# Will this change to a Trainium2 kernel pass its check?

The kernel runs 3 model parts in a row (pe, gru, lumina) on the 8 cores of one Trainium2 chip. It is written with Tile and Bass and kept as a source tree under src/, which a build step joins into one file. The check builds it, runs it in the instruction-level simulator with the race detector on, and compares the outputs with a reference. The source before the change passes.

## The change

~~~diff
--- a/src/common/banks.py
+++ b/src/common/banks.py
@@ -49,9 +49,9 @@
     ("warm_wo2", (5,), "l_wo", "l_wo", ()),
     ("down_late", (5,), "l_wo", "l_wo", ("warm_wo2",)),
     ("shift2", (6,), "l_wo", "l_wo", ("part",)),
+    ("rows0_late", (7,), "l_wo", "l_wo", ("sum",)),
     ("gate", (0, 2, 3, 5), "l_ff", "l_ff", ()),
     ("gated", (1, 6, 4, 7), "l_ff", "l_ff", ()),
-    ("rows0_late", (7,), "l_ff", "l_ff", ("gated",)),
     ("part2", (0, 1, 2, 6), "l_down", "l_down", ()),
     ("sum2", (3, 4), "l_down", "l_down", ()),
     ("rows2", (5, 7, 0, 1), "l_down", "l_down", ("part2",)),
--- a/src/common/results.py
+++ b/src/common/results.py
@@ -21,10 +21,13 @@
             key, n = f"{self.name}_{i}", src.shape[0]
             k.pool.after(line, mark)
             dst = self.buf[:, :, :, :].rearrange("i c b d -> (i c b) d").rearrange("(c r) d -> c r d", c=CORES)
-            k.x.send(key, dst[:, at * SLOTS : at * SLOTS + n], src, repeat="R p f -> S R p f")
+            k.x.send(key, dst[:, at * SLOTS : at * SLOTS + n], src, apart=True, repeat="R p f -> S R p f")
             self.keys.append(key)
         self.by_owner = True
         self.sent(k)
+    def off(self, k, line):
+        for key in self.keys:
+            k.x.off(line, key)
     def arrived(self, k, line):
         for key in self.keys:
             k.x.arrived(line, key)
--- a/src/lumina/mlp.py
+++ b/src/lumina/mlp.py
@@ -17,14 +17,12 @@
                 inst = nc.tensor.matmul(out, lhsT=w[:, c, j * P : (j + 1) * P], rhs=sb.l_sh2[:, c : c + 1], start=(c == 0), stop=(c == KC - 1))
     k.dve.after(k.pe, k.pe.mark(inst))
     return k.dve.mark(nc.vector.tensor_copy(sb.l_bgu[:, :], ps))
-def hidden(k, shifted, between):
+def hidden(k, shifted, past):
     nc, sb = k.nc, k.sb
     hid, half = {}, PARTS[0].stop
     root = sb.l_rsall[:, :, :].rearrange("p r t -> p (r t)")
     k.act.after(k.dve, shifted)
     k.dve.after(k.dve, shifted)
-    for line in (k.act, k.dve):
-        k.pe.after(line, line.n)
     def products(w, ps, j, chunks):
         for c in chunks:
             inst = nc.tensor.matmul(ps, lhsT=w[:, c, j * P : (j + 1) * P], rhs=sb.l_h2all[:, :, c], start=(c == 0), stop=(c == KC - 1), skip_group_check=True)
@@ -33,8 +31,8 @@
     k.x.arrived(k.pe, "h2a")
     for j, gate, up in pairs:
         products(sb.l_w_gate, gate, j, range(half))
-        if j == HC - 1:
-            k.pe.after(*between())
+        if j == HC // 2:
+            k.pe.after(*past)
         products(sb.l_w_up, up, j, range(half))
     k.x.arrived(k.pe, "h2b")
     k.x.arrived(k.dve, "root")
@@ -50,9 +48,9 @@
         bias = sb.l_bgu[:, HC + j : HC + j + 1]
         hid[j] = k.dve.mark(nc.vector.scalar_tensor_tensor(out=sb.l_hid[:, j], in0=u, scalar=bias, in1=sg, op0=ALU.add, op1=ALU.mult))
     return hid
-def run(k, x2_mark, shifted, between, follow):
+def run(k, x2_mark, shifted, past, follow):
     nc, sb = k.nc, k.sb
-    hid = hidden(k, shifted, between)
+    hid = hidden(k, shifted, past)
     k.send_free = k.x.so_far()
     k.stream.wait(k.pe, "l_down")
     spreads = []
--- a/src/schedule.py
+++ b/src/schedule.py
@@ -48,29 +48,30 @@
     with passage(k, "heads", plan.HEADS_USE):
         lumina.weigh_heads(k, turns, v, early, lambda: mlp.output_chunk(k, y, 7, seventh.ps, seventh.mark))
     shifted = []
+    sixth = mlp.LateChunk(k, 6, banks.of("down_late"), [(k.dve, k.dve.n)])
     def send_early():
         free = (k.act, k.act.n), (k.dve, k.dve.n)
         mark = early.rows()
         shifted.append(mlp_of_lumina.shift_columns(k, free))
+        sixth.some(16)
         k.x.arrived(k.pool, "att1")
         k.x.to_first([y1.pieces(k, (0, sb.g_y1[0:64, 0], mark))])
-    def last_rows():
-        wide, narrow = mlp.late_rows(k, y, banks.of("rows0_late"))
-        tables.use(k, tables.SILU)
-        k.x.arrived(k.pool, "h2b")
-        y0_last.spread(k, (0, sb.pe_y0n[:, 0, 768:1024], (k.act, wide)), (8, sb.pe_y0n[0:32, 1, 768:1024], (k.act, narrow)))
-        return k.act, narrow
     def send_rows(part, rows, *ready):
         k.x.to_first([y2[part].pieces(k, (0, rows, *ready))])
         y2[part].sent(k)
     with passage(k, "end", plan.END_USE, (y0, y1), (y0_last, *y2)):
-        sixth = mlp.LateChunk(k, 6, banks.of("down_late"))
         x2 = lumina.middle(k, x, send_early, sixth.some)
         mlp.output_chunk(k, y, 6, sixth.ps, sixth.mark)
+        wide, narrow = mlp.late_rows(k, y, banks.of("rows0_late"))
+        warm(k, banks.of("warm_wo2"), 5)
+        tables.use(k, tables.SILU)
+        k.x.arrived(k.pool, "h2b")
+        y0_last.spread(k, (0, sb.pe_y0n[:, 0, 768:1024], (k.act, wide)), (8, sb.pe_y0n[0:32, 1, 768:1024], (k.act, narrow)))
         for out in (y0, y1):
             out.arrived(k, k.sp)
         k.x.arrived(k.sp, "h2b")
-        mlp_of_lumina.run(k, x2, shifted[0], last_rows, send_rows)
+        mlp_of_lumina.run(k, x2, shifted[0], (k.act, narrow), send_rows)
+        y0_last.off(k, k.pool)
         k.x.departed(k.pool, k.x.so_far())
     y0.store(k, k.outs[0], slice(0, 768), (k.nc.sync,) * 2)
     y1.store(k, k.outs[1])
~~~

## Review

The change moves the row of rows0_late to another stage, the point where late rows are computed, and the send of y0_last. What does src/schedule.py show about the order of calls around the "end" passage before the change?

~~~text
$ cat -n src/schedule.py | sed -n '1,80p'
1	from concourse import mybir
2	from src.common import banks, tables
3	from src.common.results import Rows
4	from src.common.sections import passage
5	from src.common.warm import warm
6	from src.gru import layer as gru
7	from src.gru.output import rows as rows_of
8	from src.lumina import enter, fold, plan, project
9	from src.lumina import layer as lumina
10	from src.lumina import mlp as mlp_of_lumina
11	from src.pe import layer as pe
12	from src.pe import mlp
13	def run(k):
14	    with k.tc.manual_schedule(engines={mybir.EngineType.SP}):
15	        stages(k)
16	def stages(k):
17	    sb = k.sb
18	    y0, y0_last, y1 = Rows(k, "y0", 10, 768), Rows(k, "y0_last", 10, 256), Rows(k, "y1", 6, 768)
19	    y2 = [Rows(k, "y2a", 2, 768), Rows(k, "y2b", 2, 768)]
20	    with passage(k, "trunk", plan.trunk_use(sb.rows), (), (y0, y1)):
21	        y, entry, angles = pe.run(k)
22	        angles.spread(k)
23	        ones, folded, y0_rows = enter.blank(k), fold.Fold(k), mlp.RowsOf(k, y, banks.of("rows0"))
24	        weights = lumina.Late(k)
25	        g, late = gru.run(k, entry, weights.beside, folded, angles.make)
26	        x, free = enter.norm_and_send(k, g, late, lambda: y0_rows.turn(range(3)))
27	        weights.behind()
28	        folded.scale()
29	        folded.weights()
30	        last = rows_of(k, sb.l_xT[:, 0:6], (k.dve, x), banks.of("rows1_late"), sb.g_y1[:, 1], k.act)
31	        y0_rows.turn(range(3, 6))
32	        wide, narrow = y0_rows.copy(slice(0, 768))
33	        for line, mark in free:
34	            k.pe.after(line, mark)
35	        project.seed(k, folded, (0,))
36	        seventh = mlp.LateChunk(k, 7, banks.of("down_last"), [(k.act, last)])
37	        seventh.some(20)
38	        k.pe.after(k.act, narrow)
39	        project.seed(k, folded, (1,))
40	        enter.blank_rows(k)
41	        k.x.arrived(k.pool, "nall")
42	        wide_rows, narrow_rows = (0, sb.pe_y0n[:, 0, 0:768], (k.act, wide)), (8, sb.pe_y0n[0:32, 1, 0:768], (k.act, narrow))
43	        k.x.to_first([y0.pieces(k, wide_rows, narrow_rows), y1.pieces(k, (4, sb.g_y1[0:32, 1], (k.act, last)))])
44	        for out in (y0, y1):
45	            out.sent(k)
46	        turns, v = project.run(k, folded, angles.mark, ones, seventh.some)
47	    early = gru.Early(k, g)
48	    with passage(k, "heads", plan.HEADS_USE):
49	        lumina.weigh_heads(k, turns, v, early, lambda: mlp.output_chunk(k, y, 7, seventh.ps, seventh.mark))
50	    shifted = []
51	    def send_early():
52	        free = (k.act, k.act.n), (k.dve, k.dve.n)
53	        mark = early.rows()
54	        shifted.append(mlp_of_lumina.shift_columns(k, free))
55	        k.x.arrived(k.pool, "att1")
56	        k.x.to_first([y1.pieces(k, (0, sb.g_y1[0:64, 0], mark))])
57	    def last_rows():
58	        wide, narrow = mlp.late_rows(k, y, banks.of("rows0_late"))
59	        tables.use(k, tables.SILU)
60	        k.x.arrived(k.pool, "h2b")
61	        y0_last.spread(k, (0, sb.pe_y0n[:, 0, 768:1024], (k.act, wide)), (8, sb.pe_y0n[0:32, 1, 768:1024], (k.act, narrow)))
62	        return k.act, narrow
63	    def send_rows(part, rows, *ready):
64	        k.x.to_first([y2[part].pieces(k, (0, rows, *ready))])
65	        y2[part].sent(k)
66	    with passage(k, "end", plan.END_USE, (y0, y1), (y0_last, *y2)):
67	        sixth = mlp.LateChunk(k, 6, banks.of("down_late"))
68	        x2 = lumina.middle(k, x, send_early, sixth.some)
69	        mlp.output_chunk(k, y, 6, sixth.ps, sixth.mark)
70	        for out in (y0, y1):
71	            out.arrived(k, k.sp)
72	        k.x.arrived(k.sp, "h2b")
73	        mlp_of_lumina.run(k, x2, shifted[0], last_rows, send_rows)
74	        k.x.departed(k.pool, k.x.so_far())
75	    y0.store(k, k.outs[0], slice(0, 768), (k.nc.sync,) * 2)
76	    y1.store(k, k.outs[1])
77	    with passage(k, "wide", (), (y0_last,)):
78	        y0_last.arrived(k, k.sp)
79	    y0_last.store(k, k.outs[0], slice(768, 1024))
80	    with passage(k, "first", (), y2[:1]):
~~~

src/schedule.py shows last_rows ran inside mlp_of_lumina.run at line 73, after sixth and output_chunk; warm is already imported on line 5. What do banks.py lines declare for phases l_wo and l_ff?

~~~text
$ cat -n src/common/banks.py | sed -n '1,80p'
1	from src.common.stages import STAGES
2	ROWS = (
3	    ("tile", (0, 1), "start", "qkv", ()),
4	    ("q", (2,), "start", "qkv", ()),
5	    ("k", (3,), "start", "qkv", ()),
6	    ("pair", (4, 5), "start", "qkv", ()),
7	    ("v", (6,), "start", "qkv", ()),
8	    ("spare", (7,), "start", "qkv", ()),
9	    ("max", (0, 1, 2), "att", "att", ()),
10	    ("max_first", (1, 2, 3, 4), "att", "att", ("max",)),
11	    ("score", (3, 4, 5), "att", "att", ("max_first",)),
12	    ("out", (6, 7), "att", "att", ()),
13	    ("own", (1, 2), "att", "att", ("max", "max_first")),
14	    ("wo0", (0,), "att", "att", ("max",)),
15	    ("norm0", (1, 2), "att", "att", ("max", "max_first", "own")),
16	    ("wo1", (0,), "wo", "wo", ()),
17	    ("norm1", (1, 2), "wo", "wo", ()),
18	    ("up0", (3, 4, 0, 1), "wo", "up", ("wo1", "norm1")),
19	    ("wo2", (5,), "wo", "wo", ()),
20	    ("norm2", (6, 7), "wo", "wo", ()),
21	    ("up", (2, 5, 6, 7), "up", "up", ()),
22	    ("down", (0, 1, 2, 3), "down", "down", ()),
23	    ("rows0", (4, 7), "gru_out", "gru_out", ()),
24	    ("gate_rx", (0, 1), "gru", "gru", ()),
25	    ("gate_z", (2, 3), "gru", "gru", ()),
26	    ("gate_h", (4,), "gru", "gru", ()),
27	    ("state", (5, 6), "down", "gru", ()),
28	    ("warm_gru", (7,), "gru", "gru", ()),
29	    ("shift", (7, 3), "gru", "gru", ("gate_z", "warm_gru")),
30	    ("angles", (1,), "gru", "gru", ("gate_rx",)),
31	    ("late", (1, 3), "gru", "gru_out", ("gate_rx", "gate_z", "shift", "angles")),
32	    ("norm_x", (0, 2), "gru_out", "l_in", ()),
33	    ("rows1_late", (5,), "gru_out", "l_in", ()),
34	    ("down_last", (5,), "l_in", "l_qkv", ("rows1_late",)),
35	    ("warm_in", (3,), "l_in", "l_in", ()),
36	    ("pack", (0, 1, 2), "l_qkv", "l_qkv", ()),
37	    ("mean", (3, 4), "l_qkv", "l_qkv", ()),
38	    ("l_v", (6, 7), "l_qkv", "l_qkv", ()),
39	    ("l_score", (0, 1, 2), "l_att", "l_att", ()),
40	    ("l_max", (3, 4, 6), "l_att", "l_att", ()),
41	    ("l_out", (3, 4, 5), "l_att", "l_att", ("l_max",)),
42	    ("l_row", (7, 2), "l_att", "l_att", ("l_score",)),
43	    ("warm_att", (7,), "l_att", "l_att", ("l_row",)),
44	    ("early", (7,), "l_att", "l_att", ("l_row", "warm_att")),
45	    ("part", (0, 1, 2, 6), "l_wo", "l_wo", ()),
46	    ("sum", (7, 0), "l_wo", "l_wo", ("part",)),
47	    ("rows1_early", (2,), "l_wo", "l_wo", ("part",)),
48	    ("l_norm", (3, 4), "l_wo", "l_wo", ()),
49	    ("warm_wo2", (5,), "l_wo", "l_wo", ()),
50	    ("down_late", (5,), "l_wo", "l_wo", ("warm_wo2",)),
51	    ("shift2", (6,), "l_wo", "l_wo", ("part",)),
52	    ("gate", (0, 2, 3, 5), "l_ff", "l_ff", ()),
53	    ("gated", (1, 6, 4, 7), "l_ff", "l_ff", ()),
54	    ("rows0_late", (7,), "l_ff", "l_ff", ("gated",)),
55	    ("part2", (0, 1, 2, 6), "l_down", "l_down", ()),
56	    ("sum2", (3, 4), "l_down", "l_down", ()),
57	    ("rows2", (5, 7, 0, 1), "l_down", "l_down", ("part2",)),
58	)
59	def checked(rows):
60	    stage, table = STAGES.index, {}
61	    for i, (name, banks, first, last, _) in enumerate(rows):
62	        for other, others, a, b, _ in rows[:i]:
63	            meet = stage(first) <= stage(b) and stage(a) <= stage(last) and set(banks) & set(others)
64	            assert not meet or other in rows[i][4], (other, name)
65	        table[name] = banks
66	    return table
67	TABLE = checked(ROWS)
68	def of(name):
69	    banks = TABLE[name]
70	    return banks[0] if len(banks) == 1 else banks
~~~

The banks table gives sum banks 7 and 0, and down_late bank 5 shared with warm_wo2. The diff now builds LateChunk with a fourth argument and calls some(16) early. What does output_chunk in src/pe/mlp.py do on each engine, and where does LateChunk begin?

~~~text
$ cat -n src/pe/mlp.py | sed -n '1,80p'
1	from src.common import banks, vectors
2	from src.common.names import ACT, ALU, P
3	from src.pe.config import FIRST, HIDDEN, KC, OWN
4	from src.pe.plan import DN_COLS
5	HC = HIDDEN // P
6	BANKS, BANKS_FIRST, BANKS_DOWN = banks.of("up"), banks.of("up0"), banks.of("down")
7	NOW = DN_COLS // P
8	def gelu(k, j, cols, ps):
9	    return k.nc.scalar.activation(out=k.sb.pe_hid[:, j, cols], in_=ps, func=ACT.Gelu_apprx_tanh, bias=vectors.col(k, "pe_b_up", j), scale=1.0)
10	def product(k, j, c, out, rhs, start):
11	    if j % 4 == 0 and c == 0:
12	        k.stream.wait(k.pe, f"w_up{j // 4}")
13	    w = k.sb.w_up[:, j // 4, c, (j % 4) * P : (j % 4 + 1) * P]
14	    return k.nc.tensor.matmul(out, lhsT=w, rhs=rhs[:, c], start=start, stop=(c == KC - 1), skip_group_check=True)
15	def first_outs(k, part):
16	    ps, each = k.sb.bank(BANKS_FIRST[part]), HC // 4
17	    return [(each * part + i, ps[:, i * FIRST : (i + 1) * FIRST]) for i in range(each)]
18	def first_part(k, part, ready):
19	    for pair in ready:
20	        k.pe.after(*pair)
21	    for i, (j, out) in enumerate(first_outs(k, part)):
22	        for c in range(KC):
23	            inst = product(k, j, c, out, k.sb.pe_h2a, i + c == 0)
24	    return k.pe.mark(inst)
25	def up(k, ready, parts):
26	    nc, sb = k.nc, k.sb
27	    act, early = {}, [(part, *out) for part in range(4) for out in first_outs(k, part)]
28	    def take_early():
29	        part, j, out = early.pop(0)
30	        k.act.after(k.pe, parts[part])
31	        gelu(k, j, slice(0, FIRST), out)
32	    for _ in range(HC // 4):
33	        take_early()
34	    k.pe.after(*ready)
35	    for j in range(HC):
36	        ps = sb.bank(BANKS[j % 4])[:, 0 : OWN - FIRST]
37	        k.pe.after(k.act, act.get(j - 4))
38	        for c in range(KC):
39	            inst = product(k, j, c, ps, sb.pe_h2, c == 0)
40	        k.act.after(k.pe, k.pe.mark(inst))
41	        act[j] = k.act.mark(gelu(k, j, slice(FIRST, OWN), ps))
42	        if early:
43	            take_early()
44	        if j % 4 == 3:
45	            k.up_done[j // 4] = k.pe.n
46	    return act
47	def move_residual(k, mark, cols):
48	    k.pool.after(k.dve, mark)
49	    bias = k.sb.v_bdls[:, :].unsqueeze(2).broadcast_to([P, KC, cols.stop - cols.start])
50	    k.x2_moved = k.pool.mark(k.nc.gpsimd.tensor_add(k.sb.pe_x2[:, :, cols], k.sb.pe_x2e[:, :, cols], bias))
51	def output_chunk(k, y, m, ps, mark):
52	    k.dve.after(k.pe, mark)
53	    y[m] = k.dve.mark(
54	        k.nc.vector.scalar_tensor_tensor(
55	            out=k.sb.pe_y0[:, m], in0=ps, scalar=vectors.col(k, "pe_ls_m", m), in1=k.sb.pe_x2[:, m], op0=ALU.mult, op1=ALU.add
56	        )
57	    )
58	def down(k, act, follow):
59	    nc, sb = k.nc, k.sb
60	    y = {}
61	    k.dve.after(k.pool, k.x2_moved)
62	    for m in range(NOW):
63	        ps = sb.bank(BANKS_DOWN[m % 4])[:, 0:OWN]
64	        k.pe.after(k.act, act[HC // 2])
65	        k.pe.after(k.dve, y.get(m - 4))
66	        for j in range(HC):
67	            if m == 0:
68	                k.pe.after(k.act, act[j])
69	                if j % 4 == 0:
70	                    k.stream.wait(k.pe, f"w_dn{j // 4}")
71	            inst = nc.tensor.matmul(ps, lhsT=sb.w_dn[:, j, m * P : (m + 1) * P], rhs=sb.pe_hid[:, j], start=(j == 0), stop=(j == HC - 1))
72	        output_chunk(k, y, m, ps, k.pe.mark(inst))
73	        follow(m, y[m])
74	    k.down_done = k.pe.n
75	    return y
76	class LateChunk:
77	    def __init__(self, k, m, bank, free=()):
78	        self.k, self.free, self.next = k, free, 0
79	        self.ps, self.cols = k.sb.bank(bank)[:, 0:OWN], slice((m - NOW) * P, (m - NOW + 1) * P)
80	    def some(self, count=HC):
~~~

The first part of src/pe/mlp.py showed that output_chunk reads the chunk bank on DVE after the PE mark (lines 51 to 57), and LateChunk begins at line 76. What do some() and late_rows wait on and write?

~~~text
$ cat -n src/pe/mlp.py | sed -n '76,140p'
76	class LateChunk:
77	    def __init__(self, k, m, bank, free=()):
78	        self.k, self.free, self.next = k, free, 0
79	        self.ps, self.cols = k.sb.bank(bank)[:, 0:OWN], slice((m - NOW) * P, (m - NOW + 1) * P)
80	    def some(self, count=HC):
81	        k = self.k
82	        if not self.next:
83	            k.stream.wait(k.pe, "w_dn_last")
84	            for pair in self.free:
85	                k.pe.after(*pair)
86	        for j in range(self.next, min(self.next + count, HC)):
87	            inst = k.nc.tensor.matmul(self.ps, lhsT=k.sb.w_dn_last[:, j, self.cols], rhs=k.sb.pe_hid[:, j], start=(j == 0), stop=(j == HC - 1), skip_group_check=True)
88	        self.next += count
89	        if self.next >= HC:
90	            self.mark = k.pe.mark(inst)
91	class RowsOf:
92	    def __init__(self, k, y, banks):
93	        self.k, self.y = k, y
94	        self.a, self.b = k.sb.bank_bf(banks[0]), k.sb.bank_bf(banks[1])[0:32]
95	    def turn(self, chunks):
96	        k, sb = self.k, self.k.sb
97	        for m in chunks:
98	            k.pe.after(k.dve, self.y[m])
99	            k.nc.tensor.transpose(self.a[:, m * P : (m + 1) * P], sb.pe_y0[:, m, 0:P], sb.k_ident[:, :])
100	            inst = k.nc.tensor.transpose(self.b[:, m * P : (m + 1) * P], sb.pe_y0[:, m, P:OWN], sb.k_ident[:, :])
101	        self.turned = k.pe.mark(inst)
102	    def copy(self, cols):
103	        k, sb = self.k, self.k.sb
104	        k.act.after(k.pe, self.turned)
105	        wide = k.act.mark(k.nc.scalar.copy(sb.pe_y0n[:, 0, cols], self.a[:, cols]))
106	        return wide, k.act.mark(k.nc.scalar.copy(sb.pe_y0n[0:32, 1, cols], self.b[:, cols]))
107	def late_rows(k, y, bank):
108	    nc, sb, n = k.nc, k.sb, (KC - NOW) * P
109	    a, b, cols = sb.bank_bf(bank)[:, 0:n], sb.bank_bf(bank)[0:32, n : 2 * n], slice(NOW * P, KC * P)
110	    for m in range(NOW, KC):
111	        k.pe.after(k.dve, y[m])
112	        at = slice((m - NOW) * P, (m - NOW + 1) * P)
113	        nc.tensor.transpose(a[:, at], sb.pe_y0[:, m, 0:P], sb.k_ident[:, :])
114	        inst = nc.tensor.transpose(b[:, at], sb.pe_y0[:, m, P:OWN], sb.k_ident[:, :])
115	    k.act.after(k.pe, k.pe.mark(inst))
116	    wide = k.act.mark(nc.scalar.copy(sb.pe_y0n[:, 0, cols], a))
117	    return wide, k.act.mark(nc.scalar.copy(sb.pe_y0n[0:32, 1, cols], b))
~~~

The middle stage is called with send_early, which the diff changes, and sixth.some, whose object it builds with a list of waits; schedule.py line 9 imports it from src/lumina/layer.py. Where are send_early and sixth.some passed on from there?

~~~text
$ cat -n src/lumina/layer.py | sed -n '1,60p'
1	from src.lumina import attention, enter, load, output
2	def prefetch_early(k):
3	    for key, out, in_ in load.output_weights(k):
4	        k.stream.push(key, out, in_, [(k.pe, k.up_done[7])])
5	class Late:
6	    def __init__(self, k):
7	        self.k, self.free, self.loads = k, [(k.pe, k.down_done)], load.mlp_weights(k)
8	    def beside(self):
9	        for key, pieces in self.loads[:2]:
10	            self.k.stream.pieces(key, pieces, self.free, 4)
11	    def behind(self):
12	        self.k.x.off(self.k.sp, "nall")
13	        for key, pieces in self.loads[2:]:
14	            self.k.stream.pieces(key, pieces, self.free, 4)
15	class Angles:
16	    def __init__(self, k):
17	        self.batch, self.mark = enter.load_angles(k), None
18	    def spread(self, k):
19	        self.turn = enter.spread_angles(k, self.batch)
20	    def make(self):
21	        self.mark = self.turn()
22	def weigh_heads(k, turns, v, early, spare):
23	    mixed = attention.run(k, turns, v, early.seed, early.make, spare)
24	    early.keep()
25	    output.partials(k, mixed)
26	def middle(k, x, idle, fill):
27	    return output.finish(k, x, idle, fill)
~~~

layer.py line 27 hands idle and fill to output.finish. In what order are send_early and sixth.some invoked there, and where do the sum banks and bank warm_wo2 come into use?

~~~text
$ cat -n src/lumina/output.py | sed -n '1,75p'
1	from src.common import banks, consts, norm
2	from src.common.names import P
3	from src.common.warm import warm
4	from src.lumina import mod, reduce
5	from src.lumina.config import EPS, GATE_A, KC, OWN, PARTS, TOKENS, WIDTH
6	BANKS, BANKS_SUM, BANKS_NORM, BANK_SPARE = (banks.of(n) for n in ("part", "sum", "l_norm", "warm_wo2"))
7	def partials(k, mixed):
8	    nc, sb = k.nc, k.sb
9	    spreads, banks_of = [], lambda m: sb.bank(BANKS[m % 4])[:, 0:TOKENS]
10	    for i in range(2):
11	        k.stream.wait(k.pe, f"l_w_o{i}")
12	    def product(m, chunk):
13	        if m >= 4 and chunk == 0:
14	            k.pe.after(*spreads[m - 4])
15	        for h in ((0, 1), (2,))[chunk]:
16	            k.pe.after(k.dve, mixed[h])
17	        w = sb.l_w_o[:, chunk, m * P : (m + 1) * P]
18	        return nc.tensor.matmul(banks_of(m), lhsT=w, rhs=sb.l_mix[:, chunk], start=chunk == 0, stop=chunk == 1)
19	    for m in range(4):
20	        product(m, 0)
21	    for m in range(KC):
22	        if m >= 4:
23	            product(m, 0)
24	        mark = k.pe.mark(product(m, 1))
25	        spreads.append(reduce.spread(k, m, banks_of(m), mark))
26	        reduce.send(k, "att", spreads, "nall")
27	def finish(k, x_mark, idle, fill):
28	    nc, sb = k.nc, k.sb
29	    idle()
30	    parts = []
31	    k.dve.after(k.dve, x_mark)
32	    for part, chunks in enumerate(PARTS):
33	        x2 = sb.l_x2[:, chunks]
34	        reduce.gated(k, "att", part, BANKS_SUM[part], GATE_A, x2)
35	        rounded = k.dve.mark(nc.vector.tensor_add(sb.l_x2b[:, chunks], x2, sb.l_xT[:, chunks]))
36	        x2_mark = k.dve.mark(nc.vector.tensor_add(x2, x2, sb.l_xT[:, chunks]))
37	        parts += [(sb.l_x2b[:, m], k.dve, rounded) for m in range(chunks.start, chunks.stop)]
38	    total = norm.sums(k, parts, BANKS_NORM[0], OWN)
39	    def gather(part, mark):
40	        chunks = PARTS[part]
41	        k.pool.after(k.dve, mark)
42	        k.x.gather(f"h2{'ab'[part]}", sb.l_h2all[:, :, chunks].rearrange("p r c t -> p r (c t)"), sb.l_h2[:, chunks].rearrange("p c t -> p (c t)"), (k.pool, "att1"))
43	    steps = norm.split_norm(
44	        k, x2_mark, sb.l_x2[:, :, :], total, sb.l_c[:, :, :], sb.l_sq2[:, :, :], sb.l_rstd[:, 1], sb.l_rstd[:, 0], KC, OWN, WIDTH,
45	        consts.eps(k, EPS), BANKS_NORM, sb.l_h2[:, :, :], sb.l_g2[:, :], PARTS, gather,
46	    )
47	    next(steps)
48	    warm(k, BANK_SPARE, 3)
49	    k.pool.after(k.act, norm.finish(steps))
50	    k.x.gather("root", sb.l_rsall[:, :, :], sb.l_rstd[:, 0])
51	    fill()
52	    return x2_mark
~~~

output.py lines 29, 48 and 51 show idle(), then warm on bank 5, then fill(); with the diff, sixth.some(16) sits in idle() and starts bank 5 before that warm call. src/common/warm.py holds the definition. Does warm write PSUM, and does it wait for any reader of that bank?

~~~text
$ cat -n src/common/warm.py | sed -n '1,20p'
1	def warm(k, bank, count):
2	    rhs = k.sb.k_mats[:, :, :].rearrange("p a b -> p (a b)")
3	    for _ in range(count):
4	        k.nc.tensor.matmul(k.sb.bank(bank), lhsT=k.sb.k_ident[:, :], rhs=rhs, start=True, stop=True)
~~~

warm.py starts each product with start=True and waits for nothing. The diff also moves rows0_late in bank 7 to phase l_wo, behind sum, and output.py line 34 passes the sum banks to reduce.gated. What do the lines of src/lumina/reduce.py show about the sum banks?

~~~text
$ cat -n src/lumina/reduce.py | sed -n '1,60p'
1	from src.common.names import P
2	from src.lumina import mod
3	from src.lumina.config import OWN, PARTS
4	def count(part):
5	    return PARTS[part].stop - PARTS[part].start
6	def spread(k, m, ps, mark):
7	    dst, src = k.sb.l_send[:, :, m], ps.rearrange("p (s t) -> p s t", t=OWN)
8	    line, copy = ((k.act, k.nc.scalar.copy), (k.dve, k.nc.vector.tensor_copy))[m % 2]
9	    line.after(k.pe, mark)
10	    k.x.departed(line, k.send_free)
11	    return line, line.mark(copy(dst, src))
12	def send(k, key, spreads, behind):
13	    for i, chunks in enumerate(PARTS):
14	        if len(spreads) == chunks.stop:
15	            for line, mark in spreads[-2:]:
16	                k.pool.after(line, mark)
17	            dst = k.sb.l_recv[:, :, :].rearrange("p r (m t) -> p r m t", t=OWN)[:, :, chunks].rearrange("p r m t -> p r (m t)")
18	            k.x.scatter(f"{key}{i}", dst, k.sb.l_send[:, :, chunks].rearrange("p s m t -> p s (m t)"), (k.pool, behind))
19	def total(k, key, part, bank):
20	    cols, n = slice(PARTS[part].start * OWN, PARTS[part].stop * OWN), count(part) * OWN
21	    ps = k.sb.bank(bank)[:, 0:n]
22	    k.x.arrived(k.pe, f"{key}{part}")
23	    for r in range(8):
24	        inst = k.nc.tensor.matmul(ps, lhsT=k.sb.k_ident[:, :], rhs=k.sb.l_recv[:, r, cols], start=(r == 0), stop=(r == 7))
25	    return ps.rearrange("p (m t) -> p m t", t=OWN), k.pe.mark(inst)
26	def gated(k, key, part, bank, which, out):
27	    sums, mark = total(k, key, part, bank)
28	    gate = mod.vector(k, which, PARTS[part].start, count(part)).unsqueeze(2).broadcast_to([P, count(part), OWN])
29	    k.dve.after(k.pe, mark)
30	    return k.dve.chain(k.nc.vector.tensor_mul(out, sums, gate))
~~~

The reduction helper showed DVE reading the sum banks 7 and 0 after the PE mark. output_chunk scales the bank by pe_ls_m before adding pe_x2, so a wrong bank matters in proportion to that scale. How is the scale initialised in the reference, and is an output tolerance printed?

~~~text
$ grep -rnE 'ls_m|ls_mlp|layer_scale|gamma|atol|rtol|toler|error|scale' reference.py
10:def _draw(key, shape, scale, shift):
11:    return (shift + scale * jax.random.normal(key, shape, jnp.float32)).astype(jnp.bfloat16)
19:    return {'pe_x': _draw(ks[0], (1280, 1024), 1.0, 0.0), 'pe_g_a': _draw(ks[1], (1024,), 0.1, 1.0), 'pe_b_a': _draw(ks[2], (1024,), 0.1, 0.0), 'pe_w_q': _draw(ks[3], (1024, 1024), 0.040625, 0.0), 'pe_b_q': _draw(ks[4], (1024,), 0.1, 0.0), 'pe_w_k': _draw(ks[5], (1024, 1024), 0.040625, 0.0), 'pe_b_k': _draw(ks[6], (
40:def _pe(x, g_a, b_a, w_q, b_q, w_k, b_k, w_v, b_v, w_o, b_o, ls_a, g_m, b_m, w_up, b_up, w_down, b_down, ls_m, cos, sin):
41:    x, g_a, b_a, w_q, b_q, w_k, b_k, w_v, b_v, w_o, b_o, ls_a, g_m, b_m, w_up, b_up, w_down, b_down, ls_m, cos, sin = (a.astype(jnp.float32) for a in (x, g_a, b_a, w_q, b_q, w_k, b_k, w_v, b_v, w_o, b_o, ls_a, g_m, b_m, w_up, b_up, w_down, b_down, ls_m, cos, sin))
57:    y = y * ls_m
95:def reference(pe_x, pe_g_a, pe_b_a, pe_w_q, pe_b_q, pe_w_k, pe_b_k, pe_w_v, pe_b_v, pe_w_o, pe_b_o, pe_ls_a, pe_g_m, pe_b_m, pe_w_up, pe_b_up, pe_w_down, pe_b_down, pe_ls_m, pe_cos, pe_sin, gru_w_in, gru_b_in, gru_w_back, gru_h0, gru_w_o, gru_b_o, lumina_cond, lumina_w_mod, lumina_b_mod, lumina_w_q, lumina_w_k, lumi
96:    y0 = _pe(pe_x, pe_g_a, pe_b_a, pe_w_q, pe_b_q, pe_w_k, pe_b_k, pe_w_v, pe_b_v, pe_w_o, pe_b_o, pe_ls_a, pe_g_m, pe_b_m, pe_w_up, pe_b_up, pe_w_down, pe_b_down, pe_ls_m, pe_cos, pe_sin)
~~~

The grep of reference.py showed y multiplied by ls_m at line 57, not its size. LateChunk.some passes skip_group_check, and warm starts its products in the same bank with start=True. Do the docs state what start=True does to an open group, a refusal or a plain overwrite?

~~~text
$ grep -rnE 'skip_group|start=True|start flag|accumulation group|open group' docs
(library or docs, not printed)
~~~

The docs grep pointed to docs/trainium-docs/memories/02-psum.md lines 166 to 173 on the group check. Do groups started with the check skipped count as open, so that the unskipped warm products at output.py line 48 would raise an error?

~~~text
$ cat -n docs/trainium-docs/memories/02-psum.md | sed -n '166,175p'
(library or docs, not printed)
~~~

The draw of pe_ls_m was cut off by the long line and remains unread. Does a pattern anchored on that name with a scale of 0.1 or more match reference.py, which would size the error in chunk 6?

~~~text
$ grep -rnE ''"'"'pe_ls_m'"'"': _draw\(ks\[[0-9]+\], \(1024,\), (0\.[1-9]|[1-9])[0-9.]*, ' reference.py
19:    return {'pe_x': _draw(ks[0], (1280, 1024), 1.0, 0.0), 'pe_g_a': _draw(ks[1], (1024,), 0.1, 1.0), 'pe_b_a': _draw(ks[2], (1024,), 0.1, 0.0), 'pe_w_q': _draw(ks[3], (1024, 1024), 0.040625, 0.0), 'pe_b_q': _draw(ks[4], (1024,), 0.1, 0.0), 'pe_w_k': _draw(ks[5], (1024, 1024), 0.040625, 0.0), 'pe_b_k': _draw(ks[6], (
~~~

02-psum.md lines 169 and 173 say that a product with the check skipped opens no group, so its destroyed partial sum gives wrong numbers without an error. reference.py does draw pe_ls_m with a scale of at least 0.1. Unread and open: the compare tolerance. Does the run end in wrong values?

## Verdict

1. The change issues sixth.some(16) in send_early, moves late_rows before mlp_of_lumina.run, narrows the PE wait in hidden() and gives y0_last its own sent semaphores.
2. Before, output.finish ran idle() (line 29), warm(BANK_SPARE, 3) (line 48), then fill() (line 51): all products of chunk 6 followed the warm-up in bank 5.
3. Now products 0 to 15 come before line 48. banks.py lines 49 and 50 put warm_wo2 and down_late both in bank 5. warm.py uses start=True over the bank, so it replaces the partial sum with matrix constants. fill() adds the remaining products with start=False. This fires in PE order, so it is no race. skip_group_check keeps it silent (02-psum.md, 169, 173).
4. Bank 7: late_rows waits for DVE y[6] (mlp.py line 111), issued after the DVE sum reads (reduce.py lines 29 and 30). The same wait covers gate's bank 0 and bank 5. These are closed.
5. The step 3 error is scaled by pe_ls_m, drawn with a scale of at least 0.1, and reaches columns 768 to 895 of output 0: wrong values.

Forecast: wrong values.

## The check

~~~text
tile_stack_pe_gru_lumina.py: 47 modules, 2432 lines
Relative error of output 0 in the simulator: 1.132e-01
Relative error of output 1 in the simulator: 4.072e-03
Relative error of output 2 in the simulator: 4.547e-03
E   AssertionError: relative error 1.131612e-01 > 2e-2 in output 0
E   assert 0.11316117798836871 < 0.02
1 failed
~~~

## Finding the cause

The run ended in wrong values: output 0 has error 1.132e-01 against 2e-2, and outputs 1 and 2 stay near 4e-3. Which row texts in the changed banks.py for stage l_wo show a bank that only part has held and that the warm-up could take?

~~~text
$ cat -n src/common/banks.py | sed -n '43,58p'
43	    ("warm_att", (7,), "l_att", "l_att", ("l_row",)),
44	    ("early", (7,), "l_att", "l_att", ("l_row", "warm_att")),
45	    ("part", (0, 1, 2, 6), "l_wo", "l_wo", ()),
46	    ("sum", (7, 0), "l_wo", "l_wo", ("part",)),
47	    ("rows1_early", (2,), "l_wo", "l_wo", ("part",)),
48	    ("l_norm", (3, 4), "l_wo", "l_wo", ()),
49	    ("warm_wo2", (5,), "l_wo", "l_wo", ()),
50	    ("down_late", (5,), "l_wo", "l_wo", ("warm_wo2",)),
51	    ("shift2", (6,), "l_wo", "l_wo", ("part",)),
52	    ("rows0_late", (7,), "l_wo", "l_wo", ("sum",)),
53	    ("gate", (0, 2, 3, 5), "l_ff", "l_ff", ()),
54	    ("gated", (1, 6, 4, 7), "l_ff", "l_ff", ()),
55	    ("part2", (0, 1, 2, 6), "l_down", "l_down", ()),
56	    ("sum2", (3, 4), "l_down", "l_down", ()),
57	    ("rows2", (5, 7, 0, 1), "l_down", "l_down", ("part2",)),
58	)
~~~

Which lines of the changed source use warm_wo2 or BANK_SPARE from src/lumina/output.py?

~~~text
$ grep -rnE 'warm_wo2|BANK_SPARE|sixth|down_late' src
src/pe/first.py:16:        self.angles, self.fold, self.marks, self.tables = rope.Tables(k.sb.pe_angx, project.BANK_SPARE), project.Fold(), {}, {}
src/pe/first.py:29:        norm.turn(self.k, self.n, t, banks.of("tile"), project.BANK_SPARE, IDLE.get(t, 0))
src/pe/first.py:60:        k.cols = vectors.turn(k, self.loads.late, project.BANK_SPARE)
src/pe/first.py:85:    warm(k, project.BANK_SPARE, 3)
src/pe/first.py:154:        f.summed(2, 0, bank=project.BANK_SPARE)
src/pe/project.py:4:BANK_Q, BANK_K, BANKS_TURN, BANK_V, BANK_SPARE = (banks.of(n) for n in ("q", "k", "pair", "v", "spare"))
src/schedule.py:51:    sixth = mlp.LateChunk(k, 6, banks.of("down_late"), [(k.dve, k.dve.n)])
src/schedule.py:56:        sixth.some(16)
src/schedule.py:63:        x2 = lumina.middle(k, x, send_early, sixth.some)
src/schedule.py:64:        mlp.output_chunk(k, y, 6, sixth.ps, sixth.mark)
src/schedule.py:66:        warm(k, banks.of("warm_wo2"), 5)
src/common/banks.py:49:    ("warm_wo2", (5,), "l_wo", "l_wo", ()),
src/common/banks.py:50:    ("down_late", (5,), "l_wo", "l_wo", ("warm_wo2",)),
src/lumina/output.py:6:BANKS, BANKS_SUM, BANKS_NORM, BANK_SPARE = (banks.of(n) for n in ("part", "sum", "l_norm", "warm_wo2"))
src/lumina/output.py:48:    warm(k, BANK_SPARE, 3)
~~~

The grep shows warm_wo2 used by output.py line 48 and schedule.py line 66, both through the table. part's chunks 1, 5 and 9 used bank 1, copied on DVE by reduce.py line 8, and sixth first waits for the DVE count at schedule.py line 51, before either warm-up. Does the check pass with warm_wo2 in bank 1?

The check names output 0, relative error 1.132e-01 against 2e-2. In src/schedule.py line 56 the change issues sixth.some(16) inside send_early, which output.finish runs as idle() at src/lumina/output.py line 29. Those 16 of 32 products leave a half sum of chunk 6 in bank 5 (down_late, banks.py line 50). Then output.py line 48 runs warm on warm_wo2, also bank 5 (line 49), whose start=True products overwrite all 512 columns with the constants. fill() at line 51 adds products 16 to 31 to the constants, and output_chunk turns that into columns 768 to 895 of output 0. Before the change all 32 products followed the warm-up. LateChunk skips the group check, so nothing was raised.

~~~diff
--- a/src/common/banks.py
+++ b/src/common/banks.py
@@ -46,8 +46,8 @@
     ("sum", (7, 0), "l_wo", "l_wo", ("part",)),
     ("rows1_early", (2,), "l_wo", "l_wo", ("part",)),
     ("l_norm", (3, 4), "l_wo", "l_wo", ()),
-    ("warm_wo2", (5,), "l_wo", "l_wo", ()),
-    ("down_late", (5,), "l_wo", "l_wo", ("warm_wo2",)),
+    ("warm_wo2", (1,), "l_wo", "l_wo", ("part",)),
+    ("down_late", (5,), "l_wo", "l_wo", ()),
     ("shift2", (6,), "l_wo", "l_wo", ("part",)),
     ("rows0_late", (7,), "l_wo", "l_wo", ("sum",)),
     ("gate", (0, 2, 3, 5), "l_ff", "l_ff", ()),
~~~

The check likely passes: the half sum in bank 5 survives the warm-up, output 0 falls back to a few times 1e-3, and outputs 1 and 2 stay near 4e-3. Bank 1 is free of readers by the DVE wait that precedes the early products, so likely no race is reported.

~~~text
tile_stack_pe_gru_lumina.py: 47 modules, 2432 lines
Relative error of output 0 in the simulator: 2.944e-03
Relative error of output 1 in the simulator: 4.072e-03
Relative error of output 2 in the simulator: 4.547e-03
1 passed
~~~

## Why

The change makes send_early in src/schedule.py issue sixth.some(16), so products 0 to 15 of chunk 6 go to bank 5 (down_late). output.finish runs send_early as idle() at src/lumina/output.py line 29. Line 48 then runs warm on warm_wo2, also bank 5, with start=True, which destroys that partial sum. fill() at line 51 issues products 16 to 31 on what the warm-up left. The changed kernel failed with relative error 1.132e-01 in output 0, against a limit of 2e-2. Moving the warm_wo2 row to bank 1, with the overlap lists adjusted, brought output 0 to 2.944e-03, and the check passed. That run isolates the shared bank as the cause.

To carry away: the sum of chunk 6 held where no warm-up wrote its bank between its first and last product, and failed where one did.

Read before the verdict: src/schedule.py:1-80, src/common/banks.py:1-80, src/pe/mlp.py:1-80, src/pe/mlp.py:76-140, src/lumina/layer.py:1-60, src/lumina/output.py:1-75, src/common/warm.py:1-20, src/lumina/reduce.py:1-60, docs/trainium-docs/memories/02-psum.md:166-175.
